# Will this change to a Trainium2 kernel pass its check?

The kernel runs 3 model parts in a row (pythia410, gru, glmedge) on the 8 cores of one Trainium2 chip. It is written with Tile and Bass and kept as a source tree under src/, which a build step joins into one file. The check builds it, runs it in the instruction-level simulator with the race detector on, and compares the outputs with a reference. The source before the change passes.

## The change

~~~diff
--- a/src/common/lanes.py
+++ b/src/common/lanes.py
@@ -1,6 +1,8 @@
 class Lane:
-    def __init__(self, tc, eng, name):
-        self.eng, self.sem, self.n, self.seen, self.last = eng, tc.alloc_semaphore(f"lane_{name}"), 0, {}, -1
+    def __init__(self, tc, eng, name, lanes):
+        self.eng, self.sem, self.n, self.base, self.seen, self.last = eng, tc.alloc_semaphore(f"lane_{name}"), 0, 0, {}, -1
+        self.marks, self.lanes = [], lanes
+        lanes[self.sem.num] = self
     def mark(self, ins):
         at = int(ins.ins.name.split("-")[1])
         if at <= self.last:
@@ -8,15 +10,19 @@
         self.last = at
         ins.then_inc(self.sem, 1)
         self.n += 1
+        self.marks.append(at)
         return self.sem, self.n
     def wait(self, *marks):
         for sem, n in filter(None, marks):
             if self.seen.get(sem.num, 0) < n:
-                self.eng.wait_ge(sem, n)
+                base = self.lanes[sem.num].base if sem.num in self.lanes else 0
+                if n > base:
+                    self.eng.wait_ge(sem, n - base)
                 self.seen[sem.num] = n
 class Lanes:
     def __init__(self, tc, name=""):
-        nc = tc.nc
+        nc, lanes = tc.nc, {}
         for k, eng in (("pe", nc.tensor), ("act", nc.scalar), ("dve", nc.vector), ("pool", nc.gpsimd), ("sp", nc.sync)):
-            setattr(self, k, Lane(tc, eng, name + k))
+            setattr(self, k, Lane(tc, eng, name + k, lanes))
+        self.all = list(lanes.values())
 
--- a/src/common/names.py
+++ b/src/common/names.py
@@ -5,5 +5,6 @@
 P, CORES = 128, 8
 ALL, QUADS = ("core_a", "core_b", "hbm"), ("core_a", "core_b")
 FAR = -(2.0 ** 99)
+ENGINES = {mybir.EngineType.PE: "pe", mybir.EngineType.Activation: "act", mybir.EngineType.DVE: "dve", mybir.EngineType.Pool: "pool", mybir.EngineType.SP: "sp"}
 BYTES = {F32: 4, BF16: 2, I32: 4}
 
--- a/src/common/sections.py
+++ b/src/common/sections.py
@@ -1,13 +1,29 @@
 import re
+from bisect import bisect_left
+from src.common.names import ENGINES
 def lengths(nc):
     return {b.name: len(b.instructions) for b in nc.m.functions[0].blocks}
-def touched(nc, before, tensors):
-    body = [i for b in nc.m.functions[0].blocks for i in list(b.instructions)[before.get(b.name, 0):]]
-    names = {n for i in body for pair in re.findall(r"sym_ap\(([\w/]+)\)|@([\w/]+?)_set", str(i)) for n in pair}
-    return [t[(slice(None),) * len(t.shape)] for t in tensors if t.name in names]
-def close(lanes, fin):
-    for lane in (lanes.pe, lanes.act, lanes.dve, lanes.pool, lanes.sp):
-        if lane.n:
-            lane.wait((lane.sem, lane.n))
-        lane.eng.nop().then_inc(fin, 1)
+def uses(nc, before, tensors):
+    out, names = {}, {t.name for t in tensors}
+    for b in nc.m.functions[0].blocks:
+        for i in list(b.instructions)[before.get(b.name, 0):]:
+            for pair in re.findall(r"sym_ap\(([\w/]+)\)|@([\w/]+?)_set", str(i)):
+                for n in names.intersection(pair):
+                    key = n, ENGINES[i.engine]
+                    out[key] = max(out.get(key, 0), int(i.name.split("-")[1]))
+    return out
+def close(lanes, nc, before, tensors):
+    for lane in lanes.all:
+        lane.wait((lane.sem, lane.n)) if lane.n > lane.base else None
+        lane.mark(lane.eng.nop())
+    last, done = uses(nc, before, tensors), {}
+    for name in ENGINES.values():
+        lane = getattr(lanes, name)
+        done[lane.sem, lane.n - lane.base] = []
+        for t in tensors:
+            if (t.name, name) in last:
+                at = bisect_left(lane.marks, last[t.name, name]) + 1
+                done.setdefault((lane.sem, at), []).append(t[(slice(None),) * len(t.shape)])
+        lane.base, lane.marks = lane.n, []
+    return done
 
--- a/src/gru/mlp.py
+++ b/src/gru/mlp.py
@@ -13,7 +13,7 @@
     b = dve.mark(dve.eng.scalar_tensor_tensor(x1, bank.f32(n), v.f32("g_b_o"), x, op0=ALU.add, op1=ALU.add))
     bank.free = (b,)
     dve.wait(b)
-    m.x1_in[s0] = dve.mark(dve.eng.scalar_tensor_tensor(m.x1l[:, cols], x1, v.f32("g_b_mdown"), m.x1h[:, cols], op0=ALU.add, op1=ALU.subtract))
+    m.x1_in[s0] = m.x1_free = dve.mark(dve.eng.scalar_tensor_tensor(m.x1l[:, cols], x1, v.f32("g_b_mdown"), m.x1h[:, cols], op0=ALU.add, op1=ALU.subtract))
     m.xa_in, _ = X.x1.gather(m.xa[:, :, 0:n], m.x1h[:, cols], "R p t -> S p R t", a)
     yield 8 * (0.004 + n * 0.00047)
 def center(L, m, k, ring, s0, s1):
@@ -41,12 +41,11 @@
     yield 16 * (0.004 + n * 0.00047)
     pe.wait(m.sq_in)
     root, r = yield from inverse_root(L, k, ring, [m.sq[:, i, :] for i in range(KT)], n, EPS, m.rs)
-    act.wait(r, m.x1_in[s0])
+    act.wait(r, m.x1_free)
     r = act.mark(act.eng.copy(m.x1[:, 0:n], root.f32(n)))
     root.free = (r,)
     dve.wait(r, done)
-    a = dve.mark(dve.eng.tensor_tensor(out, out, m.x1[:, 0:n].unsqueeze(1).to_broadcast([P, 2, n]), op=ALU.mult))
-    m.x1_free = a
+    m.x1_free = a = dve.mark(dve.eng.tensor_tensor(out, out, m.x1[:, 0:n].unsqueeze(1).to_broadcast([P, 2, n]), op=ALU.mult))
     act.wait(a, m.hid_sent)
     for u in range(2):
         ins = act.eng.activation(m.hid[:, u * n:u * n + n], out[:, u, :], ACT.Relu, bias=m.bup[:, u:u + 1])
--- a/src/main.py
+++ b/src/main.py
@@ -8,7 +8,7 @@
 from src.common.lanes import Lanes
 from src.common.names import BF16, P
 from src.common.point import ToFirst
-from src.common.sections import close, lengths, touched
+from src.common.sections import close, lengths
 from src.common.stream import Stream
 from src.common.vectors import Vectors
 from src.common.vectors import table as vector_table
@@ -23,7 +23,7 @@
     return p_config.spec() | g_config.spec() | e_config.spec()
 def tile_stack_pythia410_gru_glmedge_kernel(tc, ins, outs):
     nc = tc.nc
-    w = SimpleNamespace(L=None)
+    w = SimpleNamespace(L=None, rows_in=[])
     w.pi, w.gi, w.ei = ({n.removeprefix(c): a for n, a in ins.items() if n.startswith(c)} for c in (p_config.N, g_config.N, e_config.N))
     w.rows_of = {}
     w.y0d = [block(nc, w, 0, outs[0][256 * c:256 * c + 256, :]) for c in range(5)]
@@ -56,7 +56,7 @@
     w.hello = hello(tc, L)
     consts.make(L, w.k)
 def store(tc, w, parts, tensors):
-    fin, rows_in, more = tc.alloc_semaphore("fin"), tc.alloc_semaphore("rows_in"), True
+    rows_all, more = (*w.y0d, *w.y1d, w.y2d), True
     while more:
         done, before = {}, lengths(tc.nc)
         with tc.tile_critical(done=done):
@@ -64,20 +64,24 @@
                 start(tc, w)
             rows, longest = next(parts)
             more = rows[-1] is not w.y1d[-1]
-            close(w.L, fin)
             if not more:
                 for n in CHANNELS:
                     getattr(w.X, n).settle(w.L.pool)
                 w.L.pool.wait(*w.hello)
+            w.S.settle(w.L.sp)
+            if rows[0] is w.y0d[0]:
+                w.L.sp.wait((w.L.pe.sem, w.L.pe.n))
+            done |= close(w.L, tc.nc, before, [*tensors, *rows_all])
+        done, rows_in = {}, tc.alloc_semaphore(f"rows_in{len(w.rows_in)}")
+        w.rows_in.append(rows_in)
+        with tc.tile_critical(done=done):
             w.L.sp.wait(*w.p.rows_sent, *w.g.rows_sent, *w.e.y2_sent)
-            w.S.settle(w.L.sp)
             w.Q.settle(w.L.sp)
             w.X.first.settle()
-            if rows[0] is w.y0d[0]:
-                w.L.sp.wait((w.L.pe.sem, w.L.pe.n))
-            w.L.sp.eng.nop().then_inc(rows_in, 1)
-            done[fin, 5] = touched(tc.nc, before, tensors)
-            done[rows_in, 1] = touched(tc.nc, before, (*w.y0d, *w.y1d, w.y2d))
+            sp = w.L.sp.eng
+            sp.clobber_nop([sp.lower_ap(d[:, :]) for d in rows])
+            sp.nop().then_inc(rows_in, 1)
+            done[rows_in, 1] = [d[:, :] for d in rows]
         with tc.If(w.pid == 0):
             for n, d in enumerate(rows):
                 queue = tc.nc.sync if more or n % 2 == 0 else tc.nc.scalar
--- a/src/schedule.py
+++ b/src/schedule.py
@@ -92,33 +92,14 @@
     for s in range(8):
         yield from steps.drive(w.L, w.g, w.p.xg, w.p.xg_in, s)
         yield from steps.step(w.L, w.g, w.v, w.X, s)
-def gru_rows(w):
+def gru_rows(w, n):
     L, g, k, ring = w.L, w.g, w.k, w.ring
-    def project(n):
-        yield from g_mlp.project(L, g, w.v, ring, w.X, w.p.odd, *GROUPS[n])
-    def center(n):
-        yield from g_mlp.center(L, g, k, ring, *GROUPS[n])
-    def narrow(n):
-        yield from g_mlp.narrow(L, g, k, ring, w.X, w.Q, w.y1d[n], *GROUPS[n])
-    def widen(n):
-        yield from g_mlp.widen(L, g, k, ring, w.X, *GROUPS[n])
-    yield from project(0)
-    yield from center(0)
-    yield from widen(0)
-    yield from narrow(0)
-    yield from g_mlp.first(L, g, k, ring, w.X, w.e.yg[:])
-    yield from project(1)
-    yield from center(1)
-    yield from widen(1)
-    yield from project(2)
-    yield from center(2)
-    yield from narrow(1)
-    yield from widen(2)
-    yield from project(3)
-    yield from center(3)
-    yield from widen(3)
-    yield from narrow(2)
-    yield from narrow(3)
+    yield from g_mlp.project(L, g, w.v, ring, w.X, w.p.odd, *GROUPS[n])
+    yield from g_mlp.center(L, g, k, ring, *GROUPS[n])
+    yield from g_mlp.widen(L, g, k, ring, w.X, *GROUPS[n])
+    yield from g_mlp.narrow(L, g, k, ring, w.X, w.Q, w.y1d[n], *GROUPS[n])
+    if n == 0:
+        yield from g_mlp.first(L, g, k, ring, w.X, w.e.yg[:])
 def glm_keys(w):
     for q in range(6):
         yield from e_prepare.keys(w.L, w.e, w.k, w.ring, q)
@@ -162,21 +143,20 @@
     yield 0.0
 ORDER = (
     ("NPNPN FF N TTTP FF FF UU BB UU O BBBB L X L",
-     "FF L O BBBB UU B FF UUX L BBBBBBBBB",
-     "FF O F BB F BBBB UU FF BBBB CC B UUC KKLL BBBBBBBBB",
-     "X FFFF GGG F B CC B F M L BBBBBBBB FF RGGGT UU BBBB CO B G BBBB R GG BBBBB UUXL",
-     "RR FFFF R GGGR BK BCC BBBB BBBB BBBB C B K BBBBBBBBB",
-     "GGG LLL RR FF CC KK FF U R GGG UUU",
-     "AC E R FF R G F GG RR B FF E BBBBBB E EE F EE"),
-    ("R EEE GGG BB B E RRR EE R E L E BBBBBB E R",),
-    ("BB E B E BBBBB R BBBB RR EEE R R",),
-    ("CCC W",),
-    ("R",),
+     "FF L O BBBB UU B FF UUX L BFBBFBBBBBB",
+     "F O C BB F BBBB C T X G FF GG UU C BBBB M UU B LL BFBBFBBFGBFGGBBB 0",
+     "F C BB F BBBB C X O BBBB 0 G FF GG UU KK C BBBB L UU B 0 BFB0BFB0BFGBFGGBBB",
+     "L F C BB F BBBB C 0 BBBB 0 G FF GG UU C BBBB KK LLL UU B 1 BFBBFEBBFGB1FGGEBFBBF L"),
+    ("C BB EEE BB 2 BB 1 BB C G GG E BB K E BB K E 2 BB E 1 E BBBB C 1 E 2 G GG B 2 E BB 1",),
+    ("BB 2 E 3 BB E BBE B 3 3 E E 3 E 3 2 EEE",),
+    ("CCC",),
+    ("3 W",),
 )
 def parts(w):
-    chains = dict(P=prepares(w), N=norms(w.L, w.p, w.k, w.ring), F=fronts(w), U=ups(w), X=spreads(w), B=backs(w), C=close(w), T=late_sends(w), O=others(w), G=gru_steps(w), R=gru_rows(w), W=fillers(w), A=tables(w),
+    chains = dict(P=prepares(w), N=norms(w.L, w.p, w.k, w.ring), F=fronts(w), U=ups(w), X=spreads(w), B=backs(w), C=close(w), T=late_sends(w), O=others(w), G=gru_steps(w), W=fillers(w), A=tables(w),
                   M=g_prepare.mlp(w.L, w.g, w.v, w.ring), K=glm_keys(w), E=glm(w), L=later_loads(w))
     rows = (w.y0d[0:3], 512), ([w.y0d[3], *w.y1d[0:2]], 512), ([w.y1d[2], w.y2d], 4096), ([w.y0d[4]], 4096), ([w.y1d[3]], 4096)
+    chains |= {str(n): gru_rows(w, n) for n in range(len(GROUPS))}
     begin(w)
     for lines, done in zip(ORDER, rows, strict=True):
         play(chains, *lines)
~~~

## Review

The diff rewrites ORDER and splits the chain R of gru_rows into the chains 0 to 3, which alters the order in which many of the chains run. Which functions do the chain letters in src/schedule.py drive?

~~~text
$ cat -n src/schedule.py | sed -n '1,80p'
1	from src.common import consts
2	from src.common.weave import play
3	from src.glmedge import attend as e_attend
4	from src.glmedge import loads as e_loads
5	from src.glmedge import prepare as e_prepare
6	from src.glmedge import project as e_project
7	from src.glmedge.output import output
8	from src.gru import loads as g_loads
9	from src.gru import mlp as g_mlp
10	from src.gru import prepare as g_prepare
11	from src.gru import steps
12	from src.gru.config import GROUPS
13	from src.pythia410 import attend, loads, prepare
14	from src.pythia410.down import down
15	from src.pythia410.ln import first, norm, norms, send, spread, warm
16	from src.pythia410.qkv import qkv
17	from src.pythia410.total import total
18	from src.pythia410.up import table, up
19	def first_loads(w):
20	    p, S, Q = w.p, w.S, w.Q
21	    loads.angles(p, S, w.pi)
22	    loads.vectors(p, S, w.pi, 0)
23	    loads.biases(p, S, w.pi)
24	    loads.first_tokens(p, Q, w.pi)
25	    loads.qkv_weights(p, Q, w.pi)
26	def begin(w):
27	    L, S, Q, k, p, ring = w.L, w.S, w.Q, w.k, w.p, w.ring
28	    loads.own_tokens(p, S, w.pi, w.pid)
29	    loads.up_weights(p, S, w.pi)
30	    loads.vectors(p, S, w.pi, 1)
31	    table(L, p, k)
32	    p.warmed = warm(L, ring, 3, p.xin[:, 1, 0:128], p.xin[:, 1, 0:512], *p.x_in[1])
33	    norm(L, p, k, 0)
34	    prepare.angles(L, p, k, ring)
35	    consts.rest(L, k)
36	    first(L, p, k, ring, 0)
37	    prepare.zeros(L, p, k)
38	def prepares(w):
39	    L, k, p, ring = w.L, w.k, w.p, w.ring
40	    prepare.qkv(L, p, k, ring)
41	    yield 0.0
42	    prepare.constants(L, p, k)
43	    yield 0.0
44	    prepare.up(L, p, ring)
45	    yield 0.0
46	def others(w):
47	    L, k, v, g, e = w.L, w.k, w.v, w.g, w.e
48	    g_loads.vectors(v, w.S, w.gi, w.pid)
49	    e_loads.vectors(v, w.S, w.ei)
50	    yield 0.0
51	    e_prepare.tables(L, e)
52	    e_loads.angles(e, w.S, w.ei)
53	    yield 0.0
54	    v.turn(L, w.ring.take(L.pe), k.ident, k.ready)
55	    yield from g_prepare.state(L, g, v, k, w.ring)
56	    yield from e_prepare.rotation(L, e, k)
57	def fronts(w):
58	    L, p, k, ring = w.L, w.p, w.k, w.ring
59	    for c in range(5):
60	        yield from qkv(L, p, k, ring, c)
61	        for t in (2 * c, 2 * c + 1):
62	            yield from attend.peaks(L, p, k, ring, t)
63	def spreads(w):
64	    for c in range(1, 5):
65	        yield from spread(w.L, w.p, c)
66	def ups(w):
67	    for c in range(5):
68	        yield from up(w.L, w.p, w.k, w.ring, c)
69	def tables(w):
70	    table(w.L, w.p, w.k)
71	    yield 0.0
72	def fillers(w):
73	    while True:
74	        warm(w.L, w.ring, 2, w.k.ident[:], w.k.wide[:], w.k.rest)
75	        yield 0.5
76	def backs(w):
77	    L, p, k, ring = w.L, w.p, w.k, w.ring
78	    for c in range(5):
79	        for stage in (attend.shift, attend.weights, attend.mix):
80	            for t in (2 * c, 2 * c + 1):
~~~

Chains begin at qkv, up, attend, spread, vectors and prepare functions; F, U and B each walk five chunks. The ORDER hunk reaches the tail of the file. Which calls stand behind L, K, E, C and T, and at which play does each chain yield?

~~~text
$ cat -n src/schedule.py | sed -n '80,159p'
80	            for t in (2 * c, 2 * c + 1):
81	                yield from stage(L, p, k, ring, t)
82	        yield from attend.turn_mix(L, p, k, ring, c)
83	        yield from down(L, p, ring, w.X, c)
84	def late_sends(w):
85	    for c in range(1, 5):
86	        send(w.p, w.X, c, *(w.p.recv_in[0] if c == 4 else ()))
87	        yield 0.0
88	def close(w):
89	    for c in range(5):
90	        yield from total(w.L, w.p, w.k, w.ring, w.X, w.Q, c, w.y0d)
91	def gru_steps(w):
92	    for s in range(8):
93	        yield from steps.drive(w.L, w.g, w.p.xg, w.p.xg_in, s)
94	        yield from steps.step(w.L, w.g, w.v, w.X, s)
95	def gru_rows(w):
96	    L, g, k, ring = w.L, w.g, w.k, w.ring
97	    def project(n):
98	        yield from g_mlp.project(L, g, w.v, ring, w.X, w.p.odd, *GROUPS[n])
99	    def center(n):
100	        yield from g_mlp.center(L, g, k, ring, *GROUPS[n])
101	    def narrow(n):
102	        yield from g_mlp.narrow(L, g, k, ring, w.X, w.Q, w.y1d[n], *GROUPS[n])
103	    def widen(n):
104	        yield from g_mlp.widen(L, g, k, ring, w.X, *GROUPS[n])
105	    yield from project(0)
106	    yield from center(0)
107	    yield from widen(0)
108	    yield from narrow(0)
109	    yield from g_mlp.first(L, g, k, ring, w.X, w.e.yg[:])
110	    yield from project(1)
111	    yield from center(1)
112	    yield from widen(1)
113	    yield from project(2)
114	    yield from center(2)
115	    yield from narrow(1)
116	    yield from widen(2)
117	    yield from project(3)
118	    yield from center(3)
119	    yield from widen(3)
120	    yield from narrow(2)
121	    yield from narrow(3)
122	def glm_keys(w):
123	    for q in range(6):
124	        yield from e_prepare.keys(w.L, w.e, w.k, w.ring, q)
125	def glm(w):
126	    L, e, k, ring = w.L, w.e, w.k, w.ring
127	    yield from e_project.rms(L, e, w.v, k, ring, w.pid, w.g.yg_in)
128	    yield from e_project.project(L, e, ring)
129	    yield from e_project.rotate(L, e, k, ring)
130	    yield from e_attend.scores(L, e, k, ring)
131	    yield from e_attend.soft(L, e, k, ring)
132	    yield from e_attend.mix(L, e, ring, w.X)
133	    yield from output(L, e, k, ring, w.X, w.Q, w.pid, w.y2d)
134	def later_loads(w):
135	    S, p, g, e = w.S, w.p, w.g, w.e
136	    S.longest, S.ahead = 512, 8
137	    S.lane.wait(p.land_in[1])
138	    loads.down_weights(p, S, w.pi)
139	    yield 0.0
140	    g_loads.recurrent(g, S, w.gi, w.pid)
141	    yield 0.0
142	    loads.columns(p, S, w.pi, w.pid)
143	    for q in range(2):
144	        e_loads.keys(e, S, w.ei, q)
145	    yield 0.0
146	    g_loads.mlp(g, S, w.gi)
147	    yield 0.0
148	    S.ahead = 3
149	    for q in range(2, 6):
150	        e_loads.keys(e, S, w.ei, q)
151	        yield 0.0
152	        if q == 3:
153	            S.lane.wait(*p.recv_in[1], g.h_in[1])
154	            e_loads.kv_weights(e, S, w.ei)
155	            e_loads.values(e, S, w.ei)
156	            yield 0.0
157	            e_loads.q_weights(e, S, w.ei, 0, *p.xT_in[4], p.xT_done[3])
158	            yield 0.0
159	    e_loads.q_weights(e, S, w.ei, 1)
~~~

later_loads stands behind L: lines 143 to 159 issue e_loads.keys, kv_weights, values and q_weights. K is e_prepare.keys and E is glm. Which tiles do these loads overwrite, and what do they wait for?

~~~text
$ cat -n src/glmedge/loads.py | sed -n '1,50p'
1	from src.common.names import P
2	def vectors(v, stream, i):
3	    v.load(stream, "e_g_a", i["g_a"][:])
4	def angles(m, stream, i):
5	    m.cs_in = [stream.load(m.csb[r:64:2, a:a + 1], i[k].rearrange("o n -> n o"), m.cs_clear)
6	               for a, k in enumerate(("cos", "sin")) for r in range(2)]
7	def keys(m, stream, i, q):
8	    src = i["k_past"].rearrange("b o (s j) e -> s (b o) j e", s=P)[:, 4 * q:4 * q + 4]
9	    m.kc_in[q] = stream.load(m.kc[:, q % 2], src, m.kc_free[q % 2])
10	def values(m, stream, i):
11	    src = i["v_past"].rearrange("b o (s j) e -> s (b o) j e", s=P)
12	    m.vc_in = stream.pieces(m.vc[:], src, 1, 12)
13	def kv_weights(m, stream, i):
14	    m.wkv_in = [x for a, k in enumerate(("w_k", "w_v"))
15	                for x in stream.pieces(m.wkv[:, :, a * P:(a + 1) * P], i[k].rearrange("(k p) c -> p k c", p=P), 1, 2)]
16	def q_weights(m, stream, i, half, *free):
17	    src, c = i["w_q"].rearrange("(k p) c -> p k c", p=P), slice(256 * half, 256 * half + 256)
18	    m.wq_in += stream.pieces(m.wq[:, :, c], src[:, :, c], 1, 8, *free)
19	def out_weights(m, stream, i, *free):
20	    m.wo_in = stream.pieces(m.wo[:], i["w_o"].rearrange("(k p) c -> p k c", p=P), 1, 4, *free)
~~~

The loads named at lines 143 to 159 of src/schedule.py write tiles whose placement those lines do not show. Where in the whole of src/ are tiles placed, shared or overlaid, and which plan files hold the offsets?

~~~text
$ grep -rnE '\.view\(|overlay|alloc|\.place\(|def plan|plan import|tile\(' src
src/main.py:37:        w.p, _, at = p_plan.place(A, at)
src/main.py:38:        w.g, at = g_plan.place(A, at)
src/main.py:39:        w.e, at = e_plan.place(A, at)
src/main.py:59:    fin, rows_in, more = tc.alloc_semaphore("fin"), tc.alloc_semaphore("rows_in"), True
src/common/arena.py:15:        return self.nc.alloc_sbuf_tensor_at(name, [P, *shape[1:]] if shape[0] == P else list(shape), dtype, offset=self.base + at)
src/common/arena.py:21:            out[name] = self.place(f"{prefix}_{name}", shape, dtype, at, own[0] if own else life)
src/common/stream.py:4:        self.sems = [tc.alloc_semaphore(f"{name}{i}") for i in range(depth)]
src/common/lanes.py:3:        self.eng, self.sem, self.n, self.seen, self.last = eng, tc.alloc_semaphore(f"lane_{name}"), 0, {}, -1
src/common/exchange.py:4:        self.arrive = [tc.alloc_semaphore(f"{name}_arrive{i}") for i in range(depth)]
src/common/exchange.py:5:        self.sent = [tc.alloc_semaphore(f"{name}_sent{i}") for i in range(depth)]
src/common/exchange.py:22:    heard, told = tc.alloc_semaphore("hello"), tc.alloc_semaphore("hello_told")
src/common/point.py:8:        self.arrive = [tc.alloc_semaphore(f"{name}_arrive{i}") for i in range(sections)]
src/common/point.py:9:        self.sent = {s: [tc.alloc_semaphore(f"{name}_sent_{s}"), 0] for s in sources}
src/pythia410/plan.py:19:    b["csr"] = arena.place("p_csr", (NT, 2, 1024), BF16, at=arena.at("p_part"), life=(0, 0))
src/pythia410/plan.py:20:    b["xin"] = arena.place("p_xin", (P, 3, D), BF16, at=arena.at("p_pT"), life=(0, 0))
src/glmedge/plan.py:18:    t["y2b"] = arena.place("e_y2b", (48, 256), BF16, arena.at("p_xs"), (5, 9))
src/glmedge/plan.py:19:    t["y2T"] = arena.place("e_y2T", (P, 2, 48), BF16, arena.at("p_xs") + 512, (5, 9))
src/glmedge/plan.py:20:    t["wq"] = arena.place("e_wq", (P, KT, 512), BF16, arena.at("p_land"), (4, 9))
src/glmedge/plan.py:21:    t["wo"] = arena.place("e_wo", (P, KT, 256), BF16, arena.at("p_wup"), (5, 9))
src/glmedge/attend.py:4:from src.glmedge.plan import BG
~~~

keys at line 9 of src/glmedge/loads.py takes kc_free[q % 2] when it is issued; values and kv_weights take no free mark. The placements are in src/glmedge/plan.py, where wq lies at p_land and wo at p_wup. Where do kc, vc and wkv lie?

~~~text
$ cat -n src/glmedge/plan.py | sed -n '1,50p'
1	from types import SimpleNamespace
2	from src.common.names import BF16, CORES, F32, P
3	from src.glmedge.config import B, G, KT
4	BG = B * G
5	def early():
6	    return [("wkv", (P, KT, 256), BF16), ("kT", (P, B, 2, P), BF16), ("vc", (P, B, 2, P), BF16), ("kc", (P, 2, 4, 2, P), BF16, (0, 3)), ("csb", (P, 2), BF16),
7	            ("csf", (P, 2), F32), ("swap", (P, 64, 2), BF16), ("rt", (P, P), BF16), ("sel", (BG, B), BF16), ("one", (P, 1), F32),
8	            ("yg", (P, CORES, 48), BF16), ("y", (P, CORES, B), BF16), ("sqy", (P, CORES, B), BF16), ("h", (P, KT, B), BF16),
9	            ("rs", (P, 2), F32), ("root", (P, B), F32), ("qkv", (P, 6, B), BF16), ("qT", (P, B, G), BF16), ("kn", (P, B), BF16), ("vn", (B, P), BF16),
10	            ("pr", (P, B, G), F32), ("mx", (BG, 2), F32), ("den", (BG, 2), F32),
11	            ("pn", (BG, B), BF16), ("pT", (P, 2, BG), BF16), ("pnT", (B, BG), BF16),
12	            ("mixb", (P, G, B), BF16), ("mixg", (P, CORES, BG), BF16)]
13	def place(arena, at):
14	    t, end = arena.table("e", early(), at)
15	    u, _ = arena.table("e", [("sT", (P, 2, BG), F32), ("p", (BG, 257), F32), ("pb", (BG, 257), BF16)],
16	                          arena.at("e_kc"), (4, 9))
17	    t |= u
18	    t["y2b"] = arena.place("e_y2b", (48, 256), BF16, arena.at("p_xs"), (5, 9))
19	    t["y2T"] = arena.place("e_y2T", (P, 2, 48), BF16, arena.at("p_xs") + 512, (5, 9))
20	    t["wq"] = arena.place("e_wq", (P, KT, 512), BF16, arena.at("p_land"), (4, 9))
21	    t["wo"] = arena.place("e_wo", (P, KT, 256), BF16, arena.at("p_wup"), (5, 9))
22	    m = SimpleNamespace(**t)
23	    m.kc_in, m.kc_free, m.kT_in, m.wq_in, m.y2_sent = {}, [None] * 2, [], [], ()
24	    return m, end
~~~

Line 6 gives kc two slots, and line 23 starts kc_free at [None, None]; sT, p and pb lie over kc, and wq over p_land. Hazard one: in the new ORDER two L plays, likely keys 2 and 3, precede the first K. Where does K set kc_free, and where does it yield?

~~~text
$ cat -n src/glmedge/prepare.py | sed -n '1,60p'
1	from src.common.names import ALU, BF16, P
2	from src.common.pe import turn
3	from src.glmedge.config import B, G
4	def tables(L, m):
5	    g, pool = L.pool.eng, L.pool
6	    a = [pool.mark(g.memset(m.swap[:], 0.0)), pool.mark(g.memset(m.one[:], 1.0)), pool.mark(g.memset(m.csb[:, 0:1], 1.0))]
7	    m.cs_clear = pool.mark(g.memset(m.csb[:, 1:2], 0.0))
8	    pool.wait(*a, m.cs_clear)
9	    g.affine_select(m.swap[:, :, 0], m.swap[:, :, 0], pattern=[[-2, 64]], compare_op=ALU.not_equal, fill=-1.0, base=-1, channel_multiplier=1)
10	    m.swap_in = pool.mark(g.affine_select(m.swap[:, :, 1], m.swap[:, :, 1], pattern=[[-2, 64]], compare_op=ALU.not_equal, fill=1.0, base=0, channel_multiplier=1))
11	    pool.wait(m.swap_in)
12	    pool.wait(pool.mark(g.memset(m.sel[:], 1.0)))
13	    pool.wait(pool.mark(g.affine_select(m.sel[:], m.sel[:], pattern=[[-G, B]], compare_op=ALU.is_ge, fill=0.0, base=0, channel_multiplier=1)))
14	    m.sel_in = pool.mark(g.affine_select(m.sel[:], m.sel[:], pattern=[[G, B]], compare_op=ALU.is_ge, fill=0.0, base=G - 1, channel_multiplier=-1))
15	    pool.wait(m.sel_in)
16	def rotation(L, m, k):
17	    dve = L.dve
18	    e = dve.eng
19	    dve.wait(*m.cs_in, m.swap_in, k.ready)
20	    a = dve.mark(e.tensor_copy(m.csf[:], m.csb[:]))
21	    dve.wait(a)
22	    a = dve.mark(e.tensor_scalar(m.rt[:], m.swap[:].rearrange("p i r -> p (i r)"), m.csf[:, 1:2], None, op0=ALU.mult))
23	    dve.wait(a)
24	    m.rt_in = dve.mark(e.scalar_tensor_tensor(m.rt[:], k.ident[:], m.csf[:, 0:1], m.rt[:], op0=ALU.mult, op1=ALU.add))
25	    yield 0.0
26	def keys(L, m, k, ring, q):
27	    pe, lane = L.pe, L.act if q % 2 else L.dve
28	    bank = ring.take(pe)
29	    pe.wait(m.kc_in[q], k.ready)
30	    out = bank.bf16(BF16, 8, P)
31	    for i in range(8):
32	        ins = turn(pe, out[:, i, :], m.kc[:, q % 2, i // 2, i % 2, :], k.ident)
33	    m.kc_free[q % 2] = a = pe.mark(ins)
34	    lane.wait(a)
35	    dst = m.kT[:, 4 * q:4 * q + 4].rearrange("p b j s -> p (b j) s")
36	    m.kT_in.append(lane.mark((lane.eng.copy if q % 2 else lane.eng.tensor_copy)(dst, out)))
37	    bank.free = (m.kT_in[-1],)
38	    yield 0.5
~~~

keys sets kc_free at line 33, reads kc[:, q % 2] at line 32 and yields once per q, so the fifth and sixth L plays decide hazard one. Which plays of ORDER really reach each chain: what does play in src/common/weave.py do with letters, repeats and spaces?

~~~text
$ cat -n src/common/weave.py | sed -n '1,50p'
1	def play(chains, *lines):
2	    for letter in "".join(lines).replace(" ", ""):
3	        if next(chains[letter], None) is None:
4	            raise ValueError(f"no piece of {letter} is left")
~~~

play advances a chain one yield per letter, so the L plays in printed ORDER are 2, 2 and 2 before the first K: the fifth and sixth issue keys 2 and 3 with kc_free None. Does load in src/common/stream.py issue at once, and what else could hold the transfer back?

~~~text
$ cat -n src/common/stream.py | sed -n '1,60p'
1	class Stream:
2	    def __init__(self, tc, lane, name, depth):
3	        self.lane, self.open, self.longest, self.ahead, self.marks = lane, [], 4096, depth, []
4	        self.sems = [tc.alloc_semaphore(f"{name}{i}") for i in range(depth)]
5	    def load(self, dst, src, *after, longest=0):
6	        k, depth = len(self.marks), len(self.sems)
7	        self.lane.wait(*after, *(self.marks[k - n] for n in {depth, self.ahead} if k >= n))
8	        self.lane.eng.dma_start(out=dst, in_=src, max_dma_last_dim=longest or self.longest).then_inc(self.sems[k % depth], 16)
9	        self.marks.append((self.sems[k % depth], 16 * (k // depth + 1)))
10	        return self.marks[-1]
11	    def pieces(self, dst, src, dim, count, *after, longest=0):
12	        n = dst.shape[dim] // count
13	        cut = lambda ap, i: ap[(slice(None),) * dim + (slice(i * n, (i + 1) * n),)]
14	        return [self.load(cut(dst, i), cut(src, i), *after, longest=longest) for i in range(count)]
15	    def store(self, dst, src, *after):
16	        self.open.append(self.load(dst, src, *after))
17	        return self.open[-1]
18	    def settle(self, lane):
19	        lane.wait(*self.open)
20	        self.open = []
~~~

load issues the DMA at once; line 7 waits the given marks and older stream marks, so keys 2 and 3 get no order against the reads of K from their own arguments. Hazard two: S.lane waits for recv_in[1] and h_in[1] before kv_weights, and q_weights is given xT_in[4] and xT_done[3]. Where are they and the kc marks set and waited for?

~~~text
$ grep -rnE 'xT_done|xT_in|recv_in|h_in\b|kc_free|kc_in|\.kc\b|land_in' src
src/gru/mlp.py:8:    pe.wait(m.h_in[s1], *m.wo_in)
src/gru/plan.py:15:    m.bank_free, m.sent, m.state_in, m.th_free, m.h_in = None, [None] * 2, None, None, {}
src/gru/steps.py:13:    pe.wait(m.h_in[s], *m.wbk_in)
src/gru/steps.py:19:    act.wait(done, m.th_free, m.bh_in)
src/gru/steps.py:36:    m.h_in[s + 1], m.sent[s % 2] = X.state.gather(m.hT[:, s + 1], m.mine[:, s % 2, :], "R p t -> S p R t", out)
src/gru/prepare.py:10:    m.bh_in = dve.mark(ins)
src/gru/prepare.py:19:    m.h_in[0] = dve.mark(dve.eng.tensor_copy(m.hT[:, 0], out[:, 0:8, :]))
src/gru/prepare.py:20:    bank.free = (m.h_in[0],)
src/schedule.py:86:        send(w.p, w.X, c, *(w.p.recv_in[0] if c == 4 else ()))
src/schedule.py:137:    S.lane.wait(p.land_in[1])
src/schedule.py:153:            S.lane.wait(*p.recv_in[1], g.h_in[1])
src/schedule.py:157:            e_loads.q_weights(e, S, w.ei, 0, *p.xT_in[4], p.xT_done[3])
src/schedule.py:161:    e_loads.out_weights(e, S, w.ei, p.xT_done[4])
src/pythia410/down.py:5:    m.recv_in[c] = [None] * 2
src/pythia410/down.py:11:            pe.wait(m.mixT_in[c], m.hid_in[c], *m.wdn_in)
src/pythia410/down.py:22:                m.recv_in[c][j], m.part_sent[j] = X.part.swap(m.recv[:, :, ts], m.part[:, :, ts], "R p S t -> S p R t", m.part_in[c], m.xg_in.get(2 * c - 2 + j))
src/pythia410/total.py:11:        pe.wait(m.recv_in[c][j])
src/pythia410/plan.py:23:    m.xh_in, m.xh_done, m.x_in, m.xs_in, m.land_in, m.xT_in, m.xT_done, m.vec_in = {}, {}, {}, {}, {}, {0: [None] * 2}, {}, {}
src/pythia410/plan.py:25:    m.mix_free, m.mixT_in, m.mixT_free, m.hid_in, m.hid_free = [None] * 2, {}, [None] * 2, {}, [None] * 2
src/pythia410/plan.py:26:    m.part_in, m.part_sent, m.mix_in, m.recv_in, m.y_read, m.rows_sent, m.xg_in = {}, [None] * 2, {}, {}, None, (), {}
src/pythia410/ln.py:15:    m.xh_in[j] = dve.mark(e.tensor_scalar(x, x, m.mv[:, j, 0:1], m.rs[:, j:j + 1], op0=ALU.subtract, op1=ALU.mult))
src/pythia410/ln.py:18:    pe.wait(m.xh_in[j], k.ready)
src/pythia410/ln.py:27:    m.xT_in[0][j] = L.act.mark(L.act.eng.copy(m.xT[0][:, :, j * P:(j + 1) * P], out))
src/pythia410/ln.py:28:    bank.free = (m.xT_in[0][j],)
src/pythia410/ln.py:51:    m.land_in[c], _ = X.xhat.gather(m.land[:, c % 3], m.xs[:, c - 1], "R p k t -> S p R k t", m.xs_in[c], *after)
src/pythia410/ln.py:54:    dve.wait(m.land_in[c], m.xT_done.get(c - 2))
src/pythia410/ln.py:56:    m.xT_in[c] = [dve.mark(dve.eng.tensor_copy(dst, m.land[:, c % 3]))] * 2
src/pythia410/up.py:11:        pe.wait(*m.xT_in[c], *m.wup_ready)
src/pythia410/up.py:12:        m.xT_done[c] = pe.mark(chain(pe, bank.f32(CH), [(m.wup[:, i, h:512:4], m.xT[c % 2][:, i, :]) for i in range(KT)]))
src/pythia410/up.py:13:        act.wait(m.xT_done[c], m.hid_free[c % 2])
src/pythia410/attend.py:86:    m.mixT_in[c] = dve.mark(dve.eng.tensor_copy(m.mixT[:, c % 2, :], out.rearrange("p j t -> p (j t)")))
src/pythia410/attend.py:87:    bank.free = (m.mixT_in[c],)
src/pythia410/qkv.py:11:        pe.wait(m.xT_in[c][j], *m.wqkv_ready)
src/glmedge/project.py:14:    m.h_in = dve.mark(ins)
src/glmedge/project.py:28:        pe.wait(m.h_in, *(m.wkv_in if c > 3 else m.wq_in))
src/glmedge/plan.py:23:    m.kc_in, m.kc_free, m.kT_in, m.wq_in, m.y2_sent = {}, [None] * 2, [], [], ()
src/glmedge/prepare.py:29:    pe.wait(m.kc_in[q], k.ready)
src/glmedge/prepare.py:32:        ins = turn(pe, out[:, i, :], m.kc[:, q % 2, i // 2, i % 2, :], k.ident)
src/glmedge/prepare.py:33:    m.kc_free[q % 2] = a = pe.mark(ins)
src/glmedge/loads.py:9:    m.kc_in[q] = stream.load(m.kc[:, q % 2], src, m.kc_free[q % 2])
~~~

kc_free is waited for at line 9 of src/glmedge/loads.py alone and set at line 33 of prepare.py, so hazard one has no other guard on kc. Hazard three: lane waits now subtract base. Where does Tile handle the done marks and clear the semaphores of tile_critical?

~~~text
$ grep -rnE 'tile_critical|done: |done\b.*(sem|clear)|sem_clear|clear_sem' lib/concourse
(library or docs, not printed)
~~~

The grep pointed to tile_rust.pyi, where line 849 declares tile_critical and line 854 its done argument; it did not show the clears. Which rule there governs (semaphore, value) in done, increments past that value, and the count at which a semaphore starts again, as n - base assumes?

~~~text
$ cat -n lib/concourse/tile_rust.pyi | sed -n '849,925p'
(library or docs, not printed)
~~~

Those stub lines show the signature of tile_critical but no rule on done, increments past a mark or clears. The changed close gives lane semaphores intermediate marks and makes later waits relative. What do the pages in docs/ say of the done marks, and do those semaphores count from zero again?

~~~text
$ grep -rnE 'done[ =\[].*(semaphore|sem|critical)|critical.*(done|clear|zero|reset)|(clear|reset|zero).*(critical|section)' docs
(library or docs, not printed)
~~~

The grep pointed to 02-tile.md line 147: done values count from the section's entry, which agrees with n - base; whether lane waits are rebased too was not read in the library. Hazard two stays open, and the mlp.py change stays unread. Hazard one stands on printed lines. Does the check report it as a data race?

## Verdict

1. The change reorders ORDER and rebases lane counts per section. Old third line: "UUC KKLL" put K 0 and 1 before the third pair of L plays. New: "UU B LL" ends before the first "KK", in the fourth line.
2. src/common/weave.py:2-3 advances one yield per letter. later_loads (src/schedule.py:134-151) yields after down, recurrent, columns with keys 0 and 1, mlp, keys 2, keys 3. L plays before that K are 2+2+2=6, so keys 2 and 3 are issued first.
3. src/glmedge/plan.py:6,23 gives kc two slots and kc_free [None, None]. src/glmedge/loads.py:9 passes kc_free[q % 2], set at prepare.py:33 alone. src/common/stream.py:7-8 then waits older stream marks only and starts the DMA.
4. PE reads kc[:, 0] for q=0 (prepare.py:29-32) after kc_in[0] and k.ready, not kc_in[2]. Before, PE's mark held back the overwrite; now nothing orders DMA 2 with that read, and likewise DMA 3 with q=1. Had the DMA landed first, values would be wrong as well, but the unordered access is likely reported first.
5. Counts: docs say done values start at section entry, which fits n - base; the reset of wait counts was not read, so it stays open, weighed low. The x1_free change in mlp.py and the rows_in sections are open too, weighed low.
6. kc decides: data race.

Forecast: data race.

## The check

~~~text
tile_stack_pythia410_gru_glmedge.py: 40 modules, 1407 lines
E   concourse.bass_interp.WorkerRaceCondition: Worker process crashed during simulation: 1 (exit code 1), 2 (exit code 1), 3 (exit code 1), 4 (exit code 1), 6 (exit code 1), 7 (exit code 1), 8 (exit code 1)
E   Worker 1 raised bass_rust.RaceCondition: Single-core race (core 0)
E   READ(timed_kernel/e_kc_176) without proper synchronization with prior op WRITE(timed_kernel/e_kc_176) that updates w4 to 64, but this READ only waited on w4 >= 48. The prior op is SDMA packets on HWDGE queue of SP (qSPDynamicHW) engines 0,1,2,3,4,5,6,7,8,9,10,11,12,13,14,15 (#52 on engine 0).
E   Prior Instruction I-2362 :  SP DMACopy wait:S[w1]>=64 out=[dt.bfloat16@timed_kernel/e_kc_176_set:[[2048, 128], [256, 4], [1, 256]]] in=[dt.bfloat16@glmedge_k_past_set+262144:[[256, 128], [32768, 4], [1, 256]]] queue=qSPDynamicHW mode=Copy oob_is_err=True cce_op=AluOpType.bypass single_packet=False ant_dge_precooked=True  update:S[w4]+=16 layer=timed_kernel
E   Current Instruction I-2866 :  PE Matmult wait:S[w9]>=48 out=[dt.bfloat16@bank3_set:[[1024, 128], [1, 128]]] in=[dt.bfloat16@timed_kernel/k_ident_94_set:[[128, 128], [1, 128]], dt.bfloat16@timed_kernel/e_kc_176_set:[[2048, 128], [1, 128]]] start_tensor_calc=True stop_tensor_calc=True is_transpose=True tile_size=(128, 128) tile_position=(0, 0)  layer=timed_kernel
E   Prior WRITE AP: PhysicalAccessPattern(ap=[[2048, 128], [256, 4], [1, 256]], offset=0, dtype=dt.bfloat16, dynamic_ap_info=None, memref='timed_kernel/e_kc_176', memsetref='timed_kernel/e_kc_176_set', shape_register=None, bass_ap=None)
E   Current READ AP: PhysicalAccessPattern(ap=[[2048, 128], [1, 128]], offset=0, dtype=dt.bfloat16, dynamic_ap_info=None, memref='timed_kernel/e_kc_176', memsetref='timed_kernel/e_kc_176_set', shape_register=None, bass_ap=None)
E   Shadow view of prior WRITE:654
E   Shadow view of current READ:1044
E   Prior Instruction Traceback:
E     File "test_sim_stack_pythia410_gru_glmedge.py", line 1161, in test_tile_stack_pythia410_gru_glmedge
E       _rtest()
E     File "test_sim_stack_pythia410_gru_glmedge.py", line 867, in test_tile_stack_pythia410_gru_glmedge
E       _ret = tile_stack_pythia410_gru_glmedge_kernel(tc, ins, outs)
E     File "src/main.py:44, in tile_stack_pythia410_gru_glmedge_kernel
E       store(tc, w, schedule__parts(w), tensors)
E     File "src/main.py:65, in store
E       rows, longest = next(parts)
E     File "src/schedule.py:162, in schedule__parts
E       common_weave__play(chains, *lines)
E     File "src/common/weave.py:3, in common_weave__play
E       if next(chains[letter], None) is None:
E     File "src/schedule.py:131, in schedule__later_loads
E       glmedge_loads__keys(e, S, w.ei, q)
E     File "src/glmedge/loads.py:9, in glmedge_loads__keys
E       m.kc_in[q] = stream.load(m.kc[:, q % 2], src, m.kc_free[q % 2])
E     File "src/common/stream.py:8, in load
E       self.lane.eng.dma_start(out=dst, in_=src, max_dma_last_dim=longest or self.longest).then_inc(self.sems[k % depth], 16)
E   Current Instruction Traceback:
E     File "test_sim_stack_pythia410_gru_glmedge.py", line 1161, in test_tile_stack_pythia410_gru_glmedge
E       _rtest()
E     File "test_sim_stack_pythia410_gru_glmedge.py", line 867, in test_tile_stack_pythia410_gru_glmedge
E       _ret = tile_stack_pythia410_gru_glmedge_kernel(tc, ins, outs)
E     File "src/main.py:44, in tile_stack_pythia410_gru_glmedge_kernel
E       store(tc, w, schedule__parts(w), tensors)
E     File "src/main.py:65, in store
E       rows, longest = next(parts)
E     File "src/schedule.py:162, in schedule__parts
E       common_weave__play(chains, *lines)
E     File "src/common/weave.py:3, in common_weave__play
...
E     File "src/common/pe.py:7, in common_pe__turn
E       return pe.eng.transpose(out, in_, ident[0:n, 0:n])
E   caused by RuntimeError: in instruction I-2866: OpDebugInfo(OpDebugInfoData { op_name: None, tensorizer_id: None, filename: Some("tile_stack_pythia410_gru_glmedge.py"), lineno: Some(216), bass_funcname: Some("common_pe__turn"), kernel_name: Some("test_tile_stack_pythia410_gru_glmedge:timed_kernel"), 
E   (The other workers' errors are in this exception's `raised`, and on stderr.)
1 failed
~~~

## Finding the cause

The check answered data race: the PE read of e_kc had waited only on w4 >= 48, while the SP DMA write of it raises w4 to 64. It confirms hazard one. Does playing K 0 and 1 before the third pair of L, with the other plays untouched, cure it?

The message names e_kc: DMA I-2362, issued through keys at src/glmedge/loads.py:9 from later_loads, writes offset 0, the slot kc[:, 0], and raises w4 to 64. PE transpose I-2866 reads that slot and had waited only for w4 >= 48. The third line of ORDER now plays LL, the fifth and sixth L, which issue keys 2 and 3, while the first KK stands in the fourth line. At that point kc_free is still [None, None], so loads.py:9 hands stream.load no mark, and the DMA starts without a wait for the PE reads of q = 0 and q = 1. The move of KK behind LL in ORDER set it off; the old third line had KK before LL. K 0 and 1 must be traced first, so that prepare.py:33 sets both marks.

~~~diff
--- a/src/schedule.py
+++ b/src/schedule.py
@@ -144,8 +144,8 @@
 ORDER = (
     ("NPNPN FF N TTTP FF FF UU BB UU O BBBB L X L",
      "FF L O BBBB UU B FF UUX L BFBBFBBBBBB",
-     "F O C BB F BBBB C T X G FF GG UU C BBBB M UU B LL BFBBFBBFGBFGGBBB 0",
-     "F C BB F BBBB C X O BBBB 0 G FF GG UU KK C BBBB L UU B 0 BFB0BFB0BFGBFGGBBB",
+     "F O C BB F BBBB C T X G FF GG UU C BBBB M UU B KK LL BFBBFBBFGBFGGBBB 0",
+     "F C BB F BBBB C X O BBBB 0 G FF GG UU C BBBB L UU B 0 BFB0BFB0BFGBFGGBBB",
      "L F C BB F BBBB C 0 BBBB 0 G FF GG UU C BBBB KK LLL UU B 1 BFBBFEBBFGB1FGGEBFBBF L"),
     ("C BB EEE BB 2 BB 1 BB C G GG E BB K E BB K E 2 BB E 1 E BBBB C 1 E 2 G GG B 2 E BB 1",),
     ("BB 2 E 3 BB E BBE B 3 3 E E 3 E 3 2 EEE",),
~~~

The race on e_kc should disappear: the loads of keys 2 and 3 wait for the PE marks of q = 0 and q = 1. The totals of K and L plays stay six and twelve. The check likely passes, with the unread parts of the change as the remaining risk.

~~~text
tile_stack_pythia410_gru_glmedge.py: 40 modules, 1407 lines
Relative error of output 0 in the simulator: 3.566e-03
Relative error of output 1 in the simulator: 1.012e-02
Relative error of output 2 in the simulator: 5.893e-03
1 passed
~~~

## Why

In the changed ORDER of src/schedule.py, the fifth and sixth L plays issue keys 2 and 3 before the first K play. kc has two slots and kc_free is still [None, None], so src/glmedge/loads.py:9 hands stream.load no mark of a PE read. The DMA of keys 2 into kc[:, 0] is not held behind the PE transposes of q = 0. The run raised RaceCondition on e_kc: this DMA raises w4 to 64, and the PE read had waited only for w4 >= 48. With only KK moved before LL, the check passed.

To carry away: issuing the reload of both kc slots before K had set kc_free failed, while playing K for a slot's previous keys before the L that reloads it held, before the change and in the version that passed.

Read before the verdict: src/schedule.py:1-80, src/schedule.py:80-159, src/glmedge/loads.py:1-50, src/glmedge/plan.py:1-50, src/glmedge/prepare.py:1-60, src/common/weave.py:1-50, src/common/stream.py:1-60, lib/concourse/tile_rust.pyi:849-925.
